# Will this change to a Trainium2 kernel pass its check?

The kernel runs 4 model parts in a row (aimv2, gmlpb, mamba370, rnnt) on the 8 cores of one Trainium2 chip. It is written with Tile and Bass and kept as a source tree under src/, which a build step joins into one file. The check builds it, runs it in the instruction-level simulator with the race detector on, and compares the outputs with a reference. The source before the change passes.

## The change

~~~diff
--- a/src/aimv2/front.py
+++ b/src/aimv2/front.py
@@ -126,5 +126,5 @@
             flips = [lambda sec, n=n, step=step: step(sec, self.s[n][:, 0:FREE], self.cs[n]) for n, step in enumerate(own)]
             self.rounds(SPLIT, ROWS + 2, Filler(flips))
 SPLIT = 8
-LAG = 3
+LAG = 2
 
--- a/src/common/stream.py
+++ b/src/common/stream.py
@@ -8,18 +8,39 @@
     def __init__(self, env):
         self.env = env
         self.sems = [env.tc.alloc_semaphore(f"load{n}") for n in range(RING)]
+        self.slots = [[env.tc.alloc_semaphore(f"piece{turn}{n}") for n in range(FLIGHT)] for turn in range(2)]
         self.count, self.gate = 0, None
     def hold(self, gate):
         self.gate = gate
+    def _begin(self, done):
+        section = self.env.tc.tile_critical(name=f"load{self.count}", done=done)
+        gate, self.count, self.gate = self.gate, self.count + 1, None
+        return section, gate
     def load(self, tile, *pairs):
-        env, sync, sem = self.env, self.env.nc.sync, self.sems[self.count % RING]
-        with env.tc.tile_critical(name=f"load{self.count}", done={(sem, 16 * len(pairs)): [tile]}):
-            if self.gate is not None:
-                sync.wait_ge(self.gate.sem, 1)
+        sync, sem = self.env.nc.sync, self.sems[self.count % RING]
+        section, gate = self._begin({(sem, 16 * len(pairs)): [tile]})
+        with section:
+            if gate is not None:
+                sync.wait_ge(gate.sem, 1)
             for out, in_ in pairs:
                 sync.dma_start(out=out, in_=in_).then_inc(sem, 16)
-        self.count, self.gate = self.count + 1, None
-        return tile
+    def load_gently(self, tile, pairs, flight=None):
+        sync, slots = self.env.nc.sync, self.slots[self.count % 2][: flight or FLIGHT]
+        counts = [len(range(n, len(pairs), len(slots))) for n in range(len(slots))]
+        section, gate = self._begin({(sem, 16 * n): [tile] for sem, n in zip(slots, counts) if n})
+        with section:
+            if gate is not None:
+                sync.wait_ge(gate.sem, 1)
+            for n, (out, in_) in enumerate(pairs):
+                sem, before = slots[n % len(slots)], n // len(slots)
+                if before:
+                    sync.wait_ge(sem, 16 * before)
+                sync.dma_start(out=out, in_=in_).then_inc(sem, 16)
+FLIGHT = 3
+def pieces(out, src, n):
+    k = out.shape[1]
+    edges = [k * i // n for i in range(n + 1)]
+    return [(out[:, lo:hi], src[:, lo:hi]) for lo, hi in zip(edges, edges[1:])]
 def tiles(ap, p=128):
     return ap.rearrange("(k p) m -> p k m", p=p)
 
--- a/src/gmlpb/weights.py
+++ b/src/gmlpb/weights.py
@@ -1,7 +1,7 @@
 from src.common import tokens
 from src.common.env import ALU, AXIS_X, BF16, F32
 from src.common.pe import flips, product
-from src.common.stream import tiles
+from src.common.stream import pieces, tiles
 from src.common.vectors import Columns, rows_of
 from src.gmlpb.config import DIM, FT, HALF, K, OWN, TOKENS, U, WIDE
 TILES = TOKENS // 128
@@ -17,7 +17,7 @@
     src = tiles(env.ins["gmlpb_w_in0"][:])
     if name == "out":
         w = env.keep("g.wout", [OWN, U, DIM], BF16)
-        env.stream.load(w, (w[:], tiles(env.ins["gmlpb_w_out0"][:], OWN)))
+        env.stream.load_gently(w, pieces(w[:], tiles(env.ins["gmlpb_w_out0"][:], OWN), 4))
     else:
         lo = {"side": HALF, "main": 0}[name]
         w = env.keep("g.w" + name, [128, K, HALF], BF16)
--- a/src/mamba370/leave.py
+++ b/src/mamba370/leave.py
@@ -2,21 +2,20 @@
 from src.common.norms import rstd_wide
 from src.common.pe import flips, matmul
 from src.common.section import Section
-from src.mamba370.config import DIM, INNER, KJ, KO, OWN
+from src.mamba370.config import DIM, INNER, KJ, OWN
 NJ = DIM // 128
 def tile(env, sec, j, f):
-    wo, got, ps, n = env["m.wo"], env[f"m.got{f}"], env.banks[1 + j // KJ], KO // 2
+    wo, got, ps = env[f"m.wo{f}"], env[f"m.got{f}"], env.banks[1 + j // KJ]
     out = ps[:, OWN * (j % KJ) : OWN * (j % KJ + 1)]
-    rows = [wo[(2 * r + f) // n][:, (2 * r + f) % n, 128 * j : 128 * (j + 1)] for r in range(8)]
-    calls = [matmul(out, rows[r], got[:, r, :], j % KJ + f + r == 0, f == 1 and r == 7, check=False) for r in range(8)]
-    sec.pe([sec.cell(got), *(sec.cell(w) for w in wo)], [sec.bank(ps)], calls)
+    calls = [matmul(out, wo[:, r, 128 * j : 128 * (j + 1)], got[:, r, :], j % KJ + f + r == 0, f == 1 and r == 7, check=False) for r in range(8)]
+    sec.pe([sec.cell(got), sec.cell(wo)], [sec.bank(ps)], calls)
 def add(env, sec, half):
     rstd, x, y, ps = env["m.rstd"], env["g.yT"], env["m.yT"], env.banks[1 + half]
     t = env.tile("m.t", [128, KJ, OWN], F32)
     cols = ps[:, 0 : KJ * OWN].rearrange("p (j t) -> p j t", j=KJ)
     sec.do("dve", [sec.bank(ps), sec.cell(rstd)], [sec.cell(t)], "tensor_tensor", out=t[:], in0=cols, in1=rstd[:].unsqueeze(1).to_broadcast([128, KJ, OWN]), op=ALU.mult)
     sec.do("dve", [sec.cell(t), sec.cell(x)], [sec.cell(y)], "tensor_tensor", out=y[:, KJ * half : KJ * (half + 1), :], in0=t[:], in1=x[:, :, 0:OWN], op=ALU.add)
-def project(env, gate):
+def project(env, gate, late):
     ones = env["c.ones"]
     env.keep("m.yT", [128, NJ, OWN], BF16)
     rstd = env.keep("m.rstd", [128, OWN], F32)
@@ -25,6 +24,9 @@
         for f in range(2):
             got, sq = env[f"m.got{f}"], env.tile("m.sq", [128, 8, OWN], BF16)
             sec.do("dve", [sec.cell(got)], [sec.cell(sq)], "tensor_tensor", out=sq[:], in0=got[:], in1=got[:], op=ALU.mult)
+            if f == 0:
+                for step in late:
+                    step(sec)
             tile(env, sec, 0, f)
             sec.pe([sec.cell(sq), sec.cell(ones)], [bank], [matmul(ps[:, 0:OWN], ones[:], sq[:, r, :], f + r == 0, f == 1 and r == 7) for r in range(8)])
             if f:
--- a/src/mamba370/plan.py
+++ b/src/mamba370/plan.py
@@ -10,8 +10,8 @@
     Buf("m.wze", KJ * VAL * 2, "a.down", "m.ssm"),
     Buf("m.wue", KJ * UCOLS * 2, "a.down", "m.ssm"),
     Buf("m.wdte", KJ * OWN_HEADS * 2, "a.down", "m.ssm"),
-    Buf("m.wo0", KO // 2 * DIM * 2, "a.down", "r.rec"),
-    Buf("m.wo1", KO // 2 * DIM * 2, "g.out", "r.rec"),
+    Buf("m.wo0", 8 * DIM * 2, "a.down", "r.rec"),
+    Buf("m.wo1", 8 * DIM * 2, "g.out", "r.rec"),
     Buf("m.cols", 64 * 4, "a.f0", "m.out"),
     Buf("m.cols.raw", 256, "a.f0", "a.f3"),
     Buf("m.conv", UT * TAPS * 256, "a.f2", "m.ssm"),
--- a/src/mamba370/weights.py
+++ b/src/mamba370/weights.py
@@ -1,9 +1,9 @@
 from concourse import bass
 from src.common.env import ACT, ALU, BF16, F32
 from src.common.pe import matmul
-from src.common.stream import tiles
+from src.common.stream import pieces, tiles
 from src.common.vectors import Columns, rows_of
-from src.mamba370.config import DIM, KJ, KO, OWN_HEADS, T, TAPS, UT, VAL, VT
+from src.mamba370.config import DIM, KJ, OWN_HEADS, T, TAPS, UT, VAL, VT
 FOLDED = (("m.wu", "m.wue", UT * 128), ("m.wz", "m.wze", VAL), ("m.wdt", "m.wdte", OWN_HEADS))
 def vectors(env):
     nc, ins, pid = env.nc, env.ins, env.pid
@@ -35,11 +35,13 @@
         w = env.keep(key, [128, 2 * KJ, n], BF16)
         env.stream.load(w, (w[:], tiles(ins["mamba370_" + name][:])))
     env.keep("m.conv", [128, UT, TAPS, 128], BF16)
-def load_out(env, half):
-    n = KO // 2
-    w = env.tile(f"m.wo{half}", [128, n, DIM], BF16)
-    env.stream.load(w, (w[:], tiles(env.ins["mamba370_w_o"][128 * n * half : 128 * n * (half + 1)])))
-    env.kept.setdefault("m.wo", []).append(w)
+def load_out(env, f):
+    w = env.keep(f"m.wo{f}", [128, 8, DIM], BF16)
+    src = env.ins["mamba370_w_o"][:].rearrange("(r f p) m -> f p r m", f=VT, p=128)[f]
+    if f:
+        env.stream.load_gently(w, pieces(w[:], src, 8))
+    else:
+        env.stream.load(w, (w[:], src))
 def diagonals(env):
     vec, table, ident = env["m.vec"], env["m.cols"], env["c.ident"]
     half, out = env.keep("m.halfg", [128, 2 * KJ], F32), env["m.conv"]
@@ -71,11 +73,9 @@
         for f in range(VT):
             sec.do("dve", [bank, sec.cell(ident)], [sec.cell(skips)], "tensor_scalar", out=skips[:, f, :], in0=ident[:], scalar1=ps[:, f : f + 1], scalar2=None, op0=ALU.mult)
     return [step]
-def gain(env, half):
-    table, g, n = env["m.cols"], env["m.vec"]["g_o"], KO // 2
-    wo = env["m.wo"][half]
-    def step(sec, k):
-        col = g[:, n * half + k : n * half + k + 1]
-        sec.do("dve", [sec.cell(table)], [sec.part(wo)], "tensor_scalar", out=wo[:, k, :], in0=wo[:, k, :], scalar1=col, scalar2=None, op0=ALU.mult)
-    return [lambda sec, k=k: step(sec, k) for k in range(n)]
+def gain(env, f):
+    table, g, wo = env["m.cols"], env["m.vec"]["g_o"], env[f"m.wo{f}"]
+    def step(sec, r):
+        sec.do("dve", [sec.cell(table)], [sec.part(wo)], "tensor_scalar", out=wo[:, r, :], in0=wo[:, r, :], scalar1=g[:, VT * r + f : VT * r + f + 1], scalar2=None, op0=ALU.mult)
+    return [lambda sec, r=r: step(sec, r) for r in range(8)]
 
--- a/src/rnnt/weights.py
+++ b/src/rnnt/weights.py
@@ -1,6 +1,6 @@
 from src.common.env import BF16
 from src.common.pe import flips
-from src.common.stream import tiles
+from src.common.stream import pieces, tiles
 from src.common.vectors import Columns, rows_of
 from src.rnnt.config import DIM, GATES, K, SEQS, U, UP
 BIAS = {"b_in": (0, GATES), "b_mup": (GATES, UP), "b_mdown": (GATES + UP, DIM), "b_o": (GATES + UP + DIM, DIM)}
@@ -23,5 +23,5 @@
     shapes = {"w_in": ("r.win", K, GATES), "w_back": ("r.wback", K, GATES), "w_o": ("r.wo", K, DIM), "w_mup": ("r.wup", K, UP), "w_mdown": ("r.wdown", U, DIM)}
     key, k, m = shapes[name]
     t = env.keep(key, [128, k, m], BF16)
-    env.stream.load(t, (t[:], tiles(env.ins["rnnt_" + name][:])))
+    env.stream.load_gently(t, pieces(t[:], tiles(env.ins["rnnt_" + name][:]), 8 if k > K else 4), 2 if name in ("w_mup", "w_mdown") else None)
 
--- a/src/schedule.py
+++ b/src/schedule.py
@@ -34,9 +34,9 @@
     norms.constants(env)
     consts.upper(env, 512)
     embed.columns(env)
-    loads.rows(env, 0, 4)
+    loads.rows(env, 0, 3)
     loads.qkv(env)
-    loads.rows(env, 4, 10)
+    loads.rows(env, 3, 10)
     loads.wo(env)
     loads.gate_up(env, 0, 0)
     loads.gate_up(env, 0, 1)
@@ -120,9 +120,9 @@
     for name in ("w_back", "w_in", "w_o"):
         rnnt_weights.load(env, name)
     gated.send(env["m.prod1"][:])
-    run_steps(env, "states", states + recur.opening(env) + mamba_weights.gain(env, 1), 3)
+    run_steps(env, "states", states + recur.opening(env), 3)
     arrived = Gate(env, "gated")
-    leave.project(env, arrived)
+    leave.project(env, arrived, mamba_weights.gain(env, 1))
     env.stream.hold(arrived)
     for name in ("w_mup", "w_mdown"):
         rnnt_weights.load(env, name)
~~~

## Review

The diff reorders loads, adds load_gently with semaphores shared by alternating turns, and moves the second w_o gain into leave.project. The hunks of src/schedule.py lie at lines 34 and 120. In what order are load_out and the other loads called up to line 101?

~~~text
$ cat -n src/schedule.py | sed -n '22,101p'
22	BUFS = SHARED + aimv2_plan.BUFS + gmlpb_plan.BUFS + mamba_plan.BUFS + rnnt_plan.BUFS
23	BANKS = aimv2_plan.BANKS
24	def run(tc, ins, outs):
25	    with ExitStack() as stack:
26	        env = Env(tc, ins, outs, Arena(tc, stack, STAGES, BUFS, BANKS))
27	        stack.enter_context(tc.manual_schedule())
28	        env.stream = Stream(env)
29	        layers(env)
30	def layers(env):
31	    env.nc.scalar.preload_act_table_set("natural_log_exp_and_others")
32	    consts.identity(env)
33	    consts.ones(env)
34	    norms.constants(env)
35	    consts.upper(env, 512)
36	    embed.columns(env)
37	    loads.rows(env, 0, 4)
38	    loads.qkv(env)
39	    loads.rows(env, 4, 10)
40	    loads.wo(env)
41	    loads.gate_up(env, 0, 0)
42	    loads.gate_up(env, 0, 1)
43	    embed.own_rows(env)
44	    permute = gmlpb_weights.load_positions(env)
45	    loads.gate_up(env, 1, 0)
46	    own = embed.own_steps(env)
47	    loads.gate_up(env, 1, 1)
48	    vectors = gmlpb_weights.vectors(env)
49	    loads.gate_up(env, 2, 0)
50	    loads.gate_up(env, 2, 1)
51	    attention = front.Front(env)
52	    attention.emit_embed()
53	    heads = embed.exchange(env, 0)
54	    attention.emit(Filler(permute))
55	    heads.send(env["a.mix0"][:])
56	    heads = embed.exchange(env, 1)
57	    attention.emit_rest(own)
58	    loads.gate_up(env, 3, 0)
59	    loads.gate_up(env, 3, 1)
60	    heads.send(env["a.mix1"][:])
61	    env.whole_banks()
62	    arrived = Gate(env, "heads")
63	    back.project(env, arrived, [env["a.vec"].step])
64	    env.stream.hold(arrived)
65	    for c in (4, 5):
66	        loads.gate_up(env, c, 0)
67	        loads.gate_up(env, c, 1)
68	    mamba_weights.vectors(env)
69	    for n in range(4):
70	        loads.down(env, n)
71	    side = inner.exchange(env)
72	    sums = gmlpb_weights.sums(env)
73	    first = Filler(vectors, gmlpb_weights.positions(env), sums[:2])
74	    back.hidden(env, env["a.chunks"], 0, 12, first)
75	    mamba_weights.load(env)
76	    taps, shift = mamba_weights.diagonals(env), gmlpb_weights.shift(env)
77	    second = Filler(sums[2:], [env["m.vec"].step], taps[:6], shift[:1], taps[6:10], shift[1:2], taps[10:14], shift[2:], taps[14:])
78	    back.hidden(env, env["a.chunks"], 12, 22, second)
79	    folds = Filler(mamba_weights.fold(env))
80	    for name in ("side", "main"):
81	        gmlpb_weights.load(env, name)
82	    mamba_weights.load_out(env, 0)
83	    back.down(env, 0, 2, folds)
84	    back.down(env, 2, 4, Filler())
85	    back.rows(env, 0, 0, 4, 0)
86	    inner.norm(env)
87	    back.down(env, 4, 6, Filler())
88	    inner.flip(env)
89	    back.down(env, 6, 8, Filler())
90	    inner.side(env)
91	    side.send(env["g.sent"][:].rearrange("p (s f) -> p s f", s=8))
92	    mixed = outer.exchange(env, 0)
93	    inner.main_half(env)
94	    run_steps(env, "small", folds.rest() + mamba_weights.small(env), 18)
95	    arrived = Gate(env, "side")
96	    outer.mix(env, 0, arrived)
97	    env.stream.hold(arrived)
98	    gmlpb_weights.load(env, "out")
99	    mixed.send(env["g.mixed0"][:])
100	    mixed = outer.exchange(env, 1)
101	    outer.mix(env, 1)
~~~

Lines 22 to 101 show load_out(env, 0) at line 82 and gmlpb_weights.load "out" at line 98 behind the hold at 97; rows, qkv and wo loads run at 37 to 40. Where in the rest of src/schedule.py do load_out(env, 1), the gains, the rnnt loads and the project call stand?

~~~text
$ cat -n src/schedule.py | sed -n '98,160p'
98	    gmlpb_weights.load(env, "out")
99	    mixed.send(env["g.mixed0"][:])
100	    mixed = outer.exchange(env, 1)
101	    outer.mix(env, 1)
102	    mixed.send(env["g.mixed1"][:])
103	    rows = enter.exchange(env)
104	    run_steps(env, "gain", mamba_weights.gain(env, 0), 9)
105	    back.rows(env, 0, 4, 8, 0)
106	    back.rows(env, 1, 0, 8, 1)
107	    outer.project(env)
108	    states = rnnt_weights.vectors(env)
109	    enter.norm(env)
110	    rows.send(env["m.own"][:].rearrange("p k t -> p (k t)"))
111	    gated = mixer.exchange(env, 0)
112	    outer.rows(env)
113	    arrived = Gate(env, "rows")
114	    heads = core.first(env, arrived, 12)
115	    gated.send(env["m.prod0"][:])
116	    gated = mixer.exchange(env, 1)
117	    core.last(env, *heads)
118	    env.stream.hold(arrived)
119	    mamba_weights.load_out(env, 1)
120	    for name in ("w_back", "w_in", "w_o"):
121	        rnnt_weights.load(env, name)
122	    gated.send(env["m.prod1"][:])
123	    run_steps(env, "states", states + recur.opening(env) + mamba_weights.gain(env, 1), 3)
124	    arrived = Gate(env, "gated")
125	    leave.project(env, arrived)
126	    env.stream.hold(arrived)
127	    for name in ("w_mup", "w_mdown"):
128	        rnnt_weights.load(env, name)
129	    emit.store(env)
130	    Store(env, 1).send([(env["g.y"][:], 0, ("grid", "tail", "b"))])
131	    recur.run(env, Filler(leave.rest(env)))
132	    Store(env, 2).send([(env["m.y"][:], 0, ("grid", "tail"))])
133	    y3 = Store(env, 3)
134	    rnnt_head.head(env)
135	    y3.send([(env["r.y"][:], 0, ("grid",))])
136	def run_steps(env, name, steps, warming):
137	    with Section(env, name) as sec:
138	        for step in steps:
139	            step(sec)
140	        warm(env, sec, warming)
~~~

Line 119 calls load_out(env, 1), 120 and 127 load five rnnt weights, and lines 123 and 125 hold the gain and project. Those gentle loads reuse slots by count parity, and wait_ge there takes 16 * before. Where does lib/concourse define tile_critical and its done argument?

~~~text
$ grep -rnE 'def tile_critical|done_sem|\bdone\b' lib/concourse
(library or docs, not printed)
~~~

The grep placed tile_critical at lib/concourse/tile_rust.pyi lines 849 to 854, with done a map from (semaphore, count) to a list of AP. Does its text say whether a count is absolute or relative, and what clears a semaphore that a later section uses again?

~~~text
$ cat -n lib/concourse/tile_rust.pyi | sed -n '845,924p'
(library or docs, not printed)
~~~

Lines 845 to 924 give signatures and no words on counts or clearing, so that question stays open. The docs may state it: does docs/ say how a done count is measured?

~~~text
$ grep -rnE 'done=|done count|tile_critical\(' docs
(library or docs, not printed)
~~~

The grep pointed to docs/trainium-docs/programming-models/02-tile.md line 147: a done value counts from the section's entry, so a semaphore can be shared. Load_gently waits inside its body for 16 times before. What does the page say of waits in the body and of two sections on one semaphore?

~~~text
$ cat -n docs/trainium-docs/programming-models/02-tile.md | sed -n '116,164p'
(library or docs, not printed)
~~~

Lines 147 and 157 of that page count done values from entry and, for a semaphore listed in done, add the entry count to the body's wait_ge and hold an increment until the earlier section's count is reached. Open hazards: order of the moved DVE gains against PE reads of m.wo1, LAG, the Sync waits, empty pieces. How does Section, imported by the diffed leave.py, order cell against part?

~~~text
$ cat -n src/common/section.py | sed -n '1,80p'
1	LANES = 2
2	ENGINES = {"pe": "tensor", "act": "scalar", "dve": "vector", "pool": "gpsimd", "sp": "sync"}
3	class Cell:
4	    def __init__(self, tile, bank=False):
5	        self.tile, self.bank = tile, bank
6	        self.wrote = None
7	        self.readers = {}
8	class Section:
9	    def __init__(self, env, name):
10	        self.env, self.name = env, name
11	        env.sections += 1
12	        self.lane = env.sections % LANES
13	        self.eng, self.sem, self.count = {}, {}, {}
14	        self.seen = {}
15	        self.cells, self.whole = [], {}
16	        self.done = {}
17	    def engine(self, e):
18	        if e not in self.eng:
19	            self.eng[e] = getattr(self.env.nc, ENGINES[e])
20	            key = (e, self.lane)
21	            if key not in self.env.lanes:
22	                self.env.lanes[key] = self.env.tc.alloc_semaphore(f"steps_{e}{self.lane}")
23	            self.sem[e], self.count[e] = self.env.lanes[key], 0
24	        return self.eng[e]
25	    def __enter__(self):
26	        self.guard = self.env.tc.tile_critical(name=self.name, done=self.done)
27	        self.guard.__enter__()
28	        return self
29	    def __exit__(self, *error):
30	        if error[0] is None:
31	            last = {}
32	            for c in self.cells:
33	                for e, n in (*c.readers.items(), *([c.wrote] if c.wrote else [])):
34	                    key = (id(c.tile), e)
35	                    last[key] = (max(n, last.get(key, (0, None))[0]), c.tile)
36	            for e in self.eng:
37	                self.done.setdefault((self.sem[e], self.count[e]), [])
38	            for (_, e), (n, tile) in last.items():
39	                self.done.setdefault((self.sem[e], n), []).append(tile)
40	        return self.guard.__exit__(*error)
41	    def part(self, tile):
42	        self.cells.append(Cell(tile))
43	        return self.cells[-1]
44	    def parts(self, tile, n):
45	        return [self.part(tile) for _ in range(n)]
46	    def cell(self, tile):
47	        return self._one(tile, False)
48	    def bank(self, tile):
49	        return self._one(tile, True)
50	    def bank_part(self, tile):
51	        self.cells.append(Cell(tile, bank=True))
52	        return self.cells[-1]
53	    def _one(self, tile, bank):
54	        if id(tile) not in self.whole:
55	            self.cells.append(Cell(tile, bank))
56	            self.whole[id(tile)] = self.cells[-1]
57	        return self.whole[id(tile)]
58	    def _wait(self, e, other, count):
59	        if self.seen.get((e, other), 0) < count:
60	            self.eng[e].wait_ge(self.sem[other], count)
61	            self.seen[e, other] = count
62	    def _waits(self, e, reads, writes):
63	        need = {}
64	        for c in (*reads, *writes):
65	            if c.wrote and (c.wrote[0] != e or e != "pe"):
66	                need[c.wrote[0]] = max(need.get(c.wrote[0], 0), c.wrote[1])
67	        for c in (*writes, *(c for c in reads if c.bank)):
68	            for other, n in c.readers.items():
69	                if other != e:
70	                    need[other] = max(need.get(other, 0), n)
71	        for other, n in need.items():
72	            self._wait(e, other, n)
73	    def _note(self, e, reads, writes):
74	        self.count[e] += 1
75	        for c in reads:
76	            c.readers[e] = self.count[e]
77	        for c in writes:
78	            c.wrote, c.readers = (e, self.count[e]), {}
79	    def do(self, e, reads, writes, call, *more, **args):
80	        engine = self.engine(e)
~~~

Section lines 41 to 57 give part() a fresh Cell outside self.whole, while cell() returns the one in it; _waits at 62 to 72 follows a Cell's own wrote. The moved gains write m.wo1 through part and PE reads it through cell. Does any other wait in project, src/mamba370/leave.py, stand between them?

~~~text
$ cat -n src/mamba370/leave.py | sed -n '1,58p'
1	from src.common.env import ALU, BF16, F32
2	from src.common.norms import rstd_wide
3	from src.common.pe import flips, matmul
4	from src.common.section import Section
5	from src.mamba370.config import DIM, INNER, KJ, KO, OWN
6	NJ = DIM // 128
7	def tile(env, sec, j, f):
8	    wo, got, ps, n = env["m.wo"], env[f"m.got{f}"], env.banks[1 + j // KJ], KO // 2
9	    out = ps[:, OWN * (j % KJ) : OWN * (j % KJ + 1)]
10	    rows = [wo[(2 * r + f) // n][:, (2 * r + f) % n, 128 * j : 128 * (j + 1)] for r in range(8)]
11	    calls = [matmul(out, rows[r], got[:, r, :], j % KJ + f + r == 0, f == 1 and r == 7, check=False) for r in range(8)]
12	    sec.pe([sec.cell(got), *(sec.cell(w) for w in wo)], [sec.bank(ps)], calls)
13	def add(env, sec, half):
14	    rstd, x, y, ps = env["m.rstd"], env["g.yT"], env["m.yT"], env.banks[1 + half]
15	    t = env.tile("m.t", [128, KJ, OWN], F32)
16	    cols = ps[:, 0 : KJ * OWN].rearrange("p (j t) -> p j t", j=KJ)
17	    sec.do("dve", [sec.bank(ps), sec.cell(rstd)], [sec.cell(t)], "tensor_tensor", out=t[:], in0=cols, in1=rstd[:].unsqueeze(1).to_broadcast([128, KJ, OWN]), op=ALU.mult)
18	    sec.do("dve", [sec.cell(t), sec.cell(x)], [sec.cell(y)], "tensor_tensor", out=y[:, KJ * half : KJ * (half + 1), :], in0=t[:], in1=x[:, :, 0:OWN], op=ALU.add)
19	def project(env, gate):
20	    ones = env["c.ones"]
21	    env.keep("m.yT", [128, NJ, OWN], BF16)
22	    rstd = env.keep("m.rstd", [128, OWN], F32)
23	    with Section(env, "mleave") as sec:
24	        ps, bank = env.banks[0], sec.bank(env.banks[0])
25	        for f in range(2):
26	            got, sq = env[f"m.got{f}"], env.tile("m.sq", [128, 8, OWN], BF16)
27	            sec.do("dve", [sec.cell(got)], [sec.cell(sq)], "tensor_tensor", out=sq[:], in0=got[:], in1=got[:], op=ALU.mult)
28	            tile(env, sec, 0, f)
29	            sec.pe([sec.cell(sq), sec.cell(ones)], [bank], [matmul(ps[:, 0:OWN], ones[:], sq[:, r, :], f + r == 0, f == 1 and r == 7) for r in range(8)])
30	            if f:
31	                gate.open(sec, "pe")
32	                rstd_wide(env, sec, rstd[:], ps[:, 0:OWN], INNER, bank, sec.cell(rstd))
33	            for j in range(1, KJ):
34	                tile(env, sec, j, f)
35	        add(env, sec, 0)
36	def rest(env):
37	    y, ident, out = env["m.yT"], env["c.ident"], env.keep("m.y", [OWN, DIM], BF16)
38	    def rows(sec, half):
39	        ps, js = env.banks[1 + half], range(KJ * half, KJ * (half + 1))
40	        tr = ps[0:OWN].bitcast(BF16)[:, 0 : 128 * KJ].rearrange("p (j d) -> p j d", j=KJ)
41	        sec.pe([sec.cell(y), sec.cell(ident)], [sec.bank(ps)], flips([tr[:, j - js[0], :] for j in js], [y[:, j, :] for j in js], ident[:]))
42	        sec.do("act", [sec.bank(ps)], [sec.part(out)], "copy", out=out[:, 128 * js[0] : 128 * (js[0] + KJ)].rearrange("p (j d) -> p j d", j=KJ), in_=tr)
43	    halves = [lambda sec, j=j, f=f: tile(env, sec, j, f) for f in range(2) for j in range(KJ, NJ)]
44	    return [lambda sec: rows(sec, 0)] + halves + [lambda sec: add(env, sec, 1), lambda sec: rows(sec, 1)]
~~~

In leave.py PE runs tile(0, f) at line 28 before the product at 29 that reads m.sq, so no m.sq wait precedes tile(0, 1) in its own turn of the loop. Section line 81 on stays unread. Do pe and do there call _waits with those Cells, or add some order between part and cell?

~~~text
$ cat -n src/common/section.py | sed -n '79,135p'
79	    def do(self, e, reads, writes, call, *more, **args):
80	        engine = self.engine(e)
81	        self._waits(e, reads, writes)
82	        ins = getattr(engine, call)(*more, **args)
83	        ins.then_inc(self.sem[e], 1)
84	        self._note(e, reads, writes)
85	        return ins
86	    def pe(self, reads, writes, calls):
87	        engine = self.engine("pe")
88	        self._waits("pe", reads, writes)
89	        for call, more, args in calls:
90	            ins = getattr(engine, call)(*more, **args)
91	        ins.then_inc(self.sem["pe"], 1)
92	        self._note("pe", reads, writes)
~~~

Lines 79 to 92 show do and pe calling _waits with exactly the Cells passed, so nothing there joins part to cell. The diff also lowers LAG at src/aimv2/front.py line 129. Which loop uses LAG there, and what does a lag of 2 change in the order of waits or bank use?

~~~text
$ cat -n src/aimv2/front.py | sed -n '50,129p'
50	        pairs = [(h[:, k, :], w[:, k, :]) if which == 2 else (w[:, k, :], h[:, k, :]) for k in range(K)]
51	        self.sec.pe([*self.cws, self.ch[i]], [cps], product(out, pairs))
52	    def evacuate(self, which, g, ps, cps, e):
53	        at, n = FREE * g, WIDTHS[g]
54	        ps = ps[:, 0:n]
55	        if which == 2:
56	            self.copy(e, [cps], [self.cv[g]], self.v[:, 4 * g : 4 * g + n // 128, :], ps.rearrange("p (b e) -> p b e", e=128))
57	        elif which == 1:
58	            self.copy(e, [cps], [self.ck[g]], self.k[:, at : at + n], ps)
59	        elif e == "act":
60	            self.sec.do(e, [cps], [self.cq[g]], "mul", out=self.q[:, at : at + n], in_=ps, mul=SCALE)
61	        else:
62	            self.sec.do(e, [cps], [self.cq[g]], "tensor_scalar", out=self.q[:, at : at + n], in0=ps, scalar1=SCALE, scalar2=None, op0=ALU.mult)
63	    def group(self, which, g, ps, cps, e):
64	        for i in range(4 * g, 4 * g + WIDTHS[g] // 128):
65	            self.project(which, i, ps, cps)
66	        self.evacuate(which, g, ps, cps, e)
67	    def thirds(self):
68	        third = lambda n, g: self.s[n][:, FREE * g : FREE * (g + 1)]
69	        keys = [(third(0, 0), self.cs[0]), (third(0, 1), self.cs[0]), (third(0, 2), self.cs2[0])]
70	        return keys, (third(1, 0), self.cs[1]), [(third(1, 1), self.cs[1]), (third(1, 2), self.cs2[1]), (third(1, 0), self.cs[1])]
71	    def emit_embed(self):
72	        with Section(self.env, "embed") as self.sec:
73	            self.cells(self.sec)
74	            keys, queries, values = self.thirds()
75	            self.warm()
76	            for i in range(3):
77	                self.square(i)
78	            self.scale(0)
79	            for i in range(ROWS):
80	                if i + 1 < ROWS:
81	                    self.scale(i + 1)
82	                self.flip(i)
83	                if i + 3 < ROWS:
84	                    self.square(i + 3)
85	                self.keep(i)
86	                if i == LAG - 1:
87	                    self.fold()
88	                if i >= LAG:
89	                    self.embed(i - LAG, keys, queries, values)
90	            for i in range(ROWS - LAG, ROWS - 2):
91	                self.embed(i, keys, queries, values)
92	            for i in (ROWS - 2, ROWS - 1):
93	                self.project(1, i, *keys[2])
94	            for g, e in enumerate(("act", "dve", "act")):
95	                self.evacuate(1, g, *keys[g], e)
96	    def embed(self, i, keys, queries, values):
97	        self.project(1, i, *keys[i // 4])
98	        if i < 4:
99	            self.project(0, i, *queries)
100	        self.project(2, i, *values[i // 4])
101	        if i == 3:
102	            self.evacuate(0, 0, *queries, "act")
103	            self.evacuate(2, 0, *values[0], "dve")
104	    def emit(self, filler):
105	        with Section(self.env, "front") as self.sec:
106	            self.cells(self.sec)
107	            _, _, values = self.thirds()
108	            self.scores(0)
109	            self.evacuate(2, 1, *values[1], "act")
110	            for i in (ROWS - 2, ROWS - 1):
111	                self.project(2, i, *values[2])
112	            self.evacuate(2, 2, *values[2], "act")
113	            self.top(0)
114	            self.scores(1)
115	            self.exp(0)
116	            self.group(0, 1, self.t[1], self.ct[1], "act")
117	            self.top(1)
118	            self.exp(1)
119	            self.divide(0)
120	            self.scores(2)
121	            self.group(0, 2, self.t[0], self.ct[0], "dve")
122	            self.rounds(0, SPLIT, filler)
123	    def emit_rest(self, own):
124	        with Section(self.env, "front2") as self.sec:
125	            Attend.cells(self, self.sec)
126	            flips = [lambda sec, n=n, step=step: step(sec, self.s[n][:, 0:FREE], self.cs[n]) for n, step in enumerate(own)]
127	            self.rounds(SPLIT, ROWS + 2, Filler(flips))
128	SPLIT = 8
129	LAG = 3
~~~

With LAG 2, lines 88 to 93 of front.py still run embed up to ROWS - 3, before the projections at 92; embed comes after keep of its row. Still open: tile sizes and whether a piece can be empty. What values have the config constants that plan.py and pieces use, and RING in stream.py?

~~~text
$ grep -rnE '^[A-Z_, ]*\b(KO|KJ|VT|U|K|UP|DIM|OWN|INNER|RING|ROWS)\b[A-Z_, ]* = |Buf\("(m\.wo|r\.w|g\.wout)' src
src/aimv2/config.py:1:TOKENS, DIM, HEADS, HEAD, HIDDEN = 1280, 1024, 8, 128, 2816
src/aimv2/config.py:2:K = DIM // 128
src/aimv2/config.py:3:ROWS = TOKENS // 128
src/common/tokens.py:6:OWN = A + B + C
src/common/stream.py:1:RING = 12
src/gmlpb/config.py:1:TOKENS, DIM, WIDE, HALF = 768, 512, 3072, 1536
src/gmlpb/config.py:2:K = DIM // 128
src/gmlpb/config.py:3:OWN = 96
src/gmlpb/config.py:6:U = HALF // OWN
src/gmlpb/plan.py:6:    Buf("g.wout", U * DIM * 2, "g.in", "g.out"),
src/mamba370/config.py:1:TOKENS, HALF, DIM = 512, 512, 1024
src/mamba370/config.py:5:VT = VAL // 128
src/mamba370/config.py:7:INNER = 2048
src/mamba370/config.py:8:KJ = HALF // 128
src/mamba370/config.py:9:KO = INNER // 128
src/mamba370/config.py:12:OWN = 64
src/mamba370/plan.py:13:    Buf("m.wo0", KO // 2 * DIM * 2, "a.down", "r.rec"),
src/mamba370/plan.py:14:    Buf("m.wo1", KO // 2 * DIM * 2, "g.out", "r.rec"),
src/rnnt/config.py:1:DIM, GATES, UP = 512, 1536, 2048
src/rnnt/config.py:3:ROWS = STEPS * SEQS
src/rnnt/config.py:4:K = DIM // 128
src/rnnt/config.py:6:U = UP // 128
src/rnnt/plan.py:4:    Buf("r.win", K * GATES * 2, "g.out", "r.rec"),
src/rnnt/plan.py:5:    Buf("r.wback", K * GATES * 2, "g.out", "r.rec"),
src/rnnt/plan.py:6:    Buf("r.wo", K * DIM * 2, "g.out", "r.head"),
src/rnnt/plan.py:7:    Buf("r.wup", K * UP * 2, "g.out", "r.head"),
src/rnnt/plan.py:8:    Buf("r.wdown", U * DIM * 2, "g.out", "r.head"),
~~~

The grep gives KO 16, so 8 * DIM * 2 equals the old m.wo sizes, and U 16 and K 4 leave no piece empty at 4 or 8 pieces. Still open: the hold on Sync and whether a gate adds a PE wait on DVE. Where are Gate, its semaphore and its open defined, and who else uses them?

~~~text
$ grep -rnE 'class Gate|gate\.open|\.open\(|gate\.sem|self\.sem = |Gate\(env|def open|def keep|stream\.hold' src
src/aimv2/front.py:40:    def keep(self, i):
src/aimv2/back.py:31:                gate.open(sec, "pe")
src/schedule.py:62:    arrived = Gate(env, "heads")
src/schedule.py:64:    env.stream.hold(arrived)
src/schedule.py:95:    arrived = Gate(env, "side")
src/schedule.py:97:    env.stream.hold(arrived)
src/schedule.py:113:    arrived = Gate(env, "rows")
src/schedule.py:118:    env.stream.hold(arrived)
src/schedule.py:124:    arrived = Gate(env, "gated")
src/schedule.py:126:    env.stream.hold(arrived)
src/common/stream.py:2:class Gate:
src/common/stream.py:4:        self.sem = env.tc.alloc_semaphore(f"gate_{name}")
src/common/stream.py:5:    def open(self, sec, engine):
src/common/stream.py:18:                sync.wait_ge(self.gate.sem, 1)
src/common/env.py:35:    def keep(self, name, shape, dtype):
src/gmlpb/outer.py:19:                gate.open(sec, "pe")
src/mamba370/core.py:18:        gate.open(sec, "pe")
src/mamba370/project.py:53:    def keep(self, f, ps, bank, e):
src/mamba370/leave.py:31:                gate.open(sec, "pe")
src/rnnt/recur.py:7:def opening(env):
~~~

The grep gave one semaphore per Gate and gate.open at leave.py line 31, after both products at lines 28 and 29 of turn f = 1, so it cannot guard tile(0, 1). It did not print open's body. The Part cells of the moved gains stay unseen by PE. What does the check report for the changed kernel?

## Verdict

1. The change moves the eight m.wo1 gains (DVE, in place) from section "states" (schedule.py 123) into project's section "mleave", in turn f = 0 after the DVE multiply that writes m.sq.
2. Before, gains and PE readers were in different sections, and with done= Tile holds later code depending on how a body used a listed tile until that tile's value is reached (02-tile.md 153). Between the instructions of one body Tile adds no waits (118).
3. The gains write through sec.part(wo), a fresh Cell (section.py 41 to 43). tile reads through sec.cell(wo), another Cell (53 to 57) with wrote None. _waits (62 to 72) follows a Cell's own wrote, and pe and do (79 to 92) add nothing.
4. DVE order is square 0, eight gains, square 1. PE's wait for square 0 precedes the gains in count. tile(0, 1) (leave.py 28) comes before the wait for square 1 (29); gate.open (31) is later. PE may read m.wo1 while DVE scales it. This weighs most and likely fires.
5. Slots: done counts from entry, body waits get the entry count, increments wait for the previous section (147, 157): closed. Pieces: K 4 and U 16 leave none empty. Size: KO 16, so 8 * DIM * 2 is unchanged.
6. LAG 2: front.py 88 to 93 still embeds rows 0 to ROWS - 3 after their keep, and the second turn of s[1] comes after line 102: closed.
7. Still open: Sync blocked by in-body waits, and the body of Gate.open. A deadlock there is less likely than the race.

Forecast: data race.

## The check

~~~text
tile_stack_aimv2_gmlpb_mamba370_rnnt.py: 41 modules, 1921 lines
E   concourse.bass_interp.WorkerRaceCondition: Worker process crashed during simulation: 1 (exit code 1), 2 (exit code 1), 3 (exit code 1), 4 (exit code 1), 6 (exit code 1), 8 (exit code 1)
E   Worker 1 raised bass_rust.RaceCondition: Single-core race (core 0)
E   READ(m_wo1_3754) without proper synchronization with prior op WRITE(m_wo1_3754) which is DVE instruction #304, but this READ is only synchronized with DVE instructions through #303.
E   Prior Instruction I-3850 : DVE TensorScalarPtr wait:S[piece00]>=48 out=[dt.bfloat16@m_wo1_3754_set:[[8192, 128], [1, 1024]]] in=[dt.bfloat16@m_wo1_3754_set:[[8192, 128], [1, 1024]], dt.float32@m_cols_1730_set+9:[[40, 128], [1, 1]]] op0=AluOpType.mult reverse0=False op1=AluOpType.bypass reverse1=False apply_transpose=False is_tensor_scalar_addr=False is_scalar_tensor_tensor=False is_tensor_tensor_scan=False negate_second_output=False  update:S[steps_dve0]++1 layer=timed_kernel
E   Current Instruction I-3901 :  PE Matmult wait:S[DMAHOSTGEN3_88]>=64 out=[dt.float32@b1_1353_set:[[512, 128], [1, 64]]] in=[dt.bfloat16@m_got1_3713_set:[[512, 128], [1, 64]], dt.bfloat16@m_wo1_3754_set:[[8192, 128], [1, 128]]] start_tensor_calc=False stop_tensor_calc=False tile_size=(128, 128) tile_position=(0, 0)  layer=timed_kernel
E   Prior WRITE AP: PhysicalAccessPattern(ap=[[8192, 128], [1, 1024]], offset=0, dtype=dt.bfloat16, dynamic_ap_info=None, memref='m_wo1_3754', memsetref='m_wo1_3754_set', shape_register=None, bass_ap=None)
E   Current READ AP: PhysicalAccessPattern(ap=[[8192, 128], [1, 128]], offset=0, dtype=dt.bfloat16, dynamic_ap_info=None, memref='m_wo1_3754', memsetref='m_wo1_3754_set', shape_register=None, bass_ap=None)
E   Shadow view of prior WRITE:1821
E   Shadow view of current READ:326
E   Prior Instruction Traceback:
E     File "test_sim_stack_aimv2_gmlpb_mamba370_rnnt.py", line 1161, in test_tile_stack_aimv2_gmlpb_mamba370_rnnt
E       _rtest()
E     File "test_sim_stack_aimv2_gmlpb_mamba370_rnnt.py", line 867, in test_tile_stack_aimv2_gmlpb_mamba370_rnnt
E       _ret = tile_stack_aimv2_gmlpb_mamba370_rnnt_kernel(tc, ins, outs)
E     File "src/main.py:19, in tile_stack_aimv2_gmlpb_mamba370_rnnt_kernel
E       schedule__run(tc, ins, outs)
E     File "src/schedule.py:29, in schedule__run
E       schedule__layers(env)
E     File "src/schedule.py:125, in schedule__layers
E       mamba370_leave__project(env, arrived, mamba370_weights__gain(env, 1))
E     File "src/mamba370/leave.py:29, in mamba370_leave__project
E       step(sec)
E     File "src/mamba370/weights.py:80, in <lambda>
E       return [lambda sec, r=r: step(sec, r) for r in range(8)]
E     File "src/mamba370/weights.py:79, in step
E       sec.do("dve", [sec.cell(table)], [sec.part(wo)], "tensor_scalar", out=wo[:, r, :], in0=wo[:, r, :], scalar1=g[:, mamba370_config__VT * r + f : mamba370_config__VT * r + f + 1], scalar2=None, op0=common_env__ALU.mult)
E     File "src/common/section.py:82, in do
E       ins = getattr(engine, call)(*more, **args)
E   Current Instruction Traceback:
E     File "test_sim_stack_aimv2_gmlpb_mamba370_rnnt.py", line 1161, in test_tile_stack_aimv2_gmlpb_mamba370_rnnt
E       _rtest()
E     File "test_sim_stack_aimv2_gmlpb_mamba370_rnnt.py", line 867, in test_tile_stack_aimv2_gmlpb_mamba370_rnnt
E       _ret = tile_stack_aimv2_gmlpb_mamba370_rnnt_kernel(tc, ins, outs)
E     File "src/main.py:19, in tile_stack_aimv2_gmlpb_mamba370_rnnt_kernel
E       schedule__run(tc, ins, outs)
E     File "src/schedule.py:29, in schedule__run
E       schedule__layers(env)
E     File "src/schedule.py:125, in schedule__layers
E       mamba370_leave__project(env, arrived, mamba370_weights__gain(env, 1))
E     File "src/mamba370/leave.py:30, in mamba370_leave__project
...
E     File "src/common/section.py:90, in pe
E       ins = getattr(engine, call)(*more, **args)
E   caused by RuntimeError: in instruction I-3901: OpDebugInfo(OpDebugInfoData { op_name: None, tensorizer_id: None, filename: Some("tile_stack_aimv2_gmlpb_mamba370_rnnt.py"), lineno: Some(206), bass_funcname: Some("common_section__Section.pe"), kernel_name: Some("test_tile_stack_aimv2_gmlpb_mamba370_rnnt:timed_kernel"), 
E   (The other workers' errors are in this exception's `raised`, and on stderr.)
1 failed
~~~

## Finding the cause

The check named a race on m_wo1 between a DVE gain, weights.py line 79, and a PE read through leave.py line 30, synchronized through DVE #303 where the write is #304. What do weights.py lines 36 to 81 look like now, and which step of gain is last in DVE order?

~~~text
$ cat -n src/mamba370/weights.py | sed -n '36,81p'
36	        env.stream.load(w, (w[:], tiles(ins["mamba370_" + name][:])))
37	    env.keep("m.conv", [128, UT, TAPS, 128], BF16)
38	def load_out(env, f):
39	    w = env.keep(f"m.wo{f}", [128, 8, DIM], BF16)
40	    src = env.ins["mamba370_w_o"][:].rearrange("(r f p) m -> f p r m", f=VT, p=128)[f]
41	    if f:
42	        env.stream.load_gently(w, pieces(w[:], src, 8))
43	    else:
44	        env.stream.load(w, (w[:], src))
45	def diagonals(env):
46	    vec, table, ident = env["m.vec"], env["m.cols"], env["c.ident"]
47	    half, out = env.keep("m.halfg", [128, 2 * KJ], F32), env["m.conv"]
48	    def halve(sec):
49	        sec.do("dve", [sec.cell(table)], [sec.cell(half)], "tensor_scalar", out=half[:], in0=vec["g_a"], scalar1=0.5, scalar2=None, op0=ALU.mult)
50	    def diagonal(sec, f, j):
51	        tap = vec[f"val{j}"][:, f : f + 1] if f < VT else vec[f"pg{j}"][:, f - VT : f - VT + 1]
52	        sec.do("dve", [sec.cell(ident), sec.cell(table)], [sec.part(out)], "tensor_scalar", out=out[:, f, j, :], in0=ident[:], scalar1=tap, scalar2=None, op0=ALU.mult)
53	    return [halve] + [lambda sec, f=f, j=j: diagonal(sec, f, j) for f in range(UT) for j in range(TAPS)]
54	def fold(env):
55	    table = env["m.cols"]
56	    tmps = [env.tile("m.wtmp", [128, UT * 128], F32) for _ in range(2)]
57	    outs = {dst: env.keep(dst, [128, KJ, n], BF16) for _, dst, n in FOLDED}
58	    def add(sec, src, dst, n, j):
59	        w, out, whole = env[src], outs[dst], tmps[j % 2]
60	        g, cg = (env["m.halfg"], sec.cell(env["m.halfg"])) if src == "m.wz" else (env["m.vec"]["g_a"], sec.cell(table))
61	        t = whole[:, 0:n]
62	        sec.do("dve", [sec.cell(w), cg], [sec.cell(whole)], "tensor_scalar", out=t, in0=w[:, KJ + j, :], scalar1=g[:, KJ + j : KJ + j + 1], scalar2=None, op0=ALU.mult)
63	        sec.do("dve", [sec.cell(w), sec.cell(whole)], [sec.part(out)], "scalar_tensor_tensor", out=out[:, j, :], in0=w[:, j, :], scalar=g[:, j : j + 1], in1=t, op0=ALU.mult, op1=ALU.add)
64	    return [lambda sec, a=a, b=b, n=n, j=j: add(sec, a, b, n, j) for a, b, n in FOLDED for j in range(KJ)]
65	def small(env):
66	    out, skips = env.keep("m.a", [128, OWN_HEADS], F32), env.keep("m.dskip", [128, VT, 128], BF16)
67	    raw, half, skip, ident = env["m.araw"], env["m.half"], env["m.skipr"], env["c.ident"]
68	    def step(sec):
69	        sec.do("act", [sec.cell(raw)], [sec.cell(out)], "activation", out=out[:], in_=raw[:], func=ACT.Exp)
70	        sec.do("dve", [], [sec.cell(out)], "tensor_scalar", out=out[:], in0=out[:], scalar1=-1.0, scalar2=None, op0=ALU.mult)
71	        ps, bank = env.banks[7], sec.bank(env.banks[7])
72	        sec.pe([sec.cell(half), sec.cell(skip)], [bank], [matmul(ps[:, 0:VT], half[:], skip[:], True, True)])
73	        for f in range(VT):
74	            sec.do("dve", [bank, sec.cell(ident)], [sec.cell(skips)], "tensor_scalar", out=skips[:, f, :], in0=ident[:], scalar1=ps[:, f : f + 1], scalar2=None, op0=ALU.mult)
75	    return [step]
76	def gain(env, f):
77	    table, g, wo = env["m.cols"], env["m.vec"]["g_o"], env[f"m.wo{f}"]
78	    def step(sec, r):
79	        sec.do("dve", [sec.cell(table)], [sec.part(wo)], "tensor_scalar", out=wo[:, r, :], in0=wo[:, r, :], scalar1=g[:, VT * r + f : VT * r + f + 1], scalar2=None, op0=ALU.mult)
80	    return [lambda sec, r=r: step(sec, r) for r in range(8)]
~~~

The same race report places the PE read through leave.py line 30 and the gain at line 29. In the changed file, which Cells does tile pass to sec.pe, and do the calls of the late steps stand before every tile(0, 1) read in the emitted order?

~~~text
$ cat -n src/mamba370/leave.py | sed -n '6,46p'
6	NJ = DIM // 128
7	def tile(env, sec, j, f):
8	    wo, got, ps = env[f"m.wo{f}"], env[f"m.got{f}"], env.banks[1 + j // KJ]
9	    out = ps[:, OWN * (j % KJ) : OWN * (j % KJ + 1)]
10	    calls = [matmul(out, wo[:, r, 128 * j : 128 * (j + 1)], got[:, r, :], j % KJ + f + r == 0, f == 1 and r == 7, check=False) for r in range(8)]
11	    sec.pe([sec.cell(got), sec.cell(wo)], [sec.bank(ps)], calls)
12	def add(env, sec, half):
13	    rstd, x, y, ps = env["m.rstd"], env["g.yT"], env["m.yT"], env.banks[1 + half]
14	    t = env.tile("m.t", [128, KJ, OWN], F32)
15	    cols = ps[:, 0 : KJ * OWN].rearrange("p (j t) -> p j t", j=KJ)
16	    sec.do("dve", [sec.bank(ps), sec.cell(rstd)], [sec.cell(t)], "tensor_tensor", out=t[:], in0=cols, in1=rstd[:].unsqueeze(1).to_broadcast([128, KJ, OWN]), op=ALU.mult)
17	    sec.do("dve", [sec.cell(t), sec.cell(x)], [sec.cell(y)], "tensor_tensor", out=y[:, KJ * half : KJ * (half + 1), :], in0=t[:], in1=x[:, :, 0:OWN], op=ALU.add)
18	def project(env, gate, late):
19	    ones = env["c.ones"]
20	    env.keep("m.yT", [128, NJ, OWN], BF16)
21	    rstd = env.keep("m.rstd", [128, OWN], F32)
22	    with Section(env, "mleave") as sec:
23	        ps, bank = env.banks[0], sec.bank(env.banks[0])
24	        for f in range(2):
25	            got, sq = env[f"m.got{f}"], env.tile("m.sq", [128, 8, OWN], BF16)
26	            sec.do("dve", [sec.cell(got)], [sec.cell(sq)], "tensor_tensor", out=sq[:], in0=got[:], in1=got[:], op=ALU.mult)
27	            if f == 0:
28	                for step in late:
29	                    step(sec)
30	            tile(env, sec, 0, f)
31	            sec.pe([sec.cell(sq), sec.cell(ones)], [bank], [matmul(ps[:, 0:OWN], ones[:], sq[:, r, :], f + r == 0, f == 1 and r == 7) for r in range(8)])
32	            if f:
33	                gate.open(sec, "pe")
34	                rstd_wide(env, sec, rstd[:], ps[:, 0:OWN], INNER, bank, sec.cell(rstd))
35	            for j in range(1, KJ):
36	                tile(env, sec, j, f)
37	        add(env, sec, 0)
38	def rest(env):
39	    y, ident, out = env["m.yT"], env["c.ident"], env.keep("m.y", [OWN, DIM], BF16)
40	    def rows(sec, half):
41	        ps, js = env.banks[1 + half], range(KJ * half, KJ * (half + 1))
42	        tr = ps[0:OWN].bitcast(BF16)[:, 0 : 128 * KJ].rearrange("p (j d) -> p j d", j=KJ)
43	        sec.pe([sec.cell(y), sec.cell(ident)], [sec.bank(ps)], flips([tr[:, j - js[0], :] for j in js], [y[:, j, :] for j in js], ident[:]))
44	        sec.do("act", [sec.bank(ps)], [sec.part(out)], "copy", out=out[:, 128 * js[0] : 128 * (js[0] + KJ)].rearrange("p (j d) -> p j d", j=KJ), in_=tr)
45	    halves = [lambda sec, j=j, f=f: tile(env, sec, j, f) for f in range(2) for j in range(KJ, NJ)]
46	    return [lambda sec: rows(sec, 0)] + halves + [lambda sec: add(env, sec, 1), lambda sec: rows(sec, 1)]
~~~

Weights.py line 79 is where gain passes a part Cell for each r, and r = 7 is the last DVE step. Leave.py lines 28 to 30 place the eight steps before tile(0, 0), and line 11 reads through sec.cell(wo). Does recording the last step in that shared Cell order PE after all eight gains?

The message names a PE Matmult reading m_wo1 (leave.py line 30) against DVE TensorScalarPtr #304 (weights.py line 79), with PE synchronized through #303. The change moved gain(env, 1) from section "states" to leave.project lines 27 to 29, in the same section "mleave" as its first PE readers, tile(0, 1) to tile(3, 1). Each gain writes through sec.part(wo), a fresh Cell (section.py 41 to 43); tile reads sec.cell(wo) (leave.py 11), whose wrote is None, so _waits asks for no DVE count. The one DVE wait that _waits gives PE in "mleave" before tile(0, 1) is for square 0, count 1; the gains are counts 2 to 9. If step r = 7 writes the shared Cell, its wrote is DVE count 9, and PE waits for 9 increments, hence for all eight gains.

~~~diff
--- a/src/mamba370/weights.py
+++ b/src/mamba370/weights.py
@@ -76,6 +76,7 @@
 def gain(env, f):
     table, g, wo = env["m.cols"], env["m.vec"]["g_o"], env[f"m.wo{f}"]
     def step(sec, r):
-        sec.do("dve", [sec.cell(table)], [sec.part(wo)], "tensor_scalar", out=wo[:, r, :], in0=wo[:, r, :], scalar1=g[:, VT * r + f : VT * r + f + 1], scalar2=None, op0=ALU.mult)
+        out = sec.cell(wo) if r == 7 else sec.part(wo)
+        sec.do("dve", [sec.cell(table)], [out], "tensor_scalar", out=wo[:, r, :], in0=wo[:, r, :], scalar1=g[:, VT * r + f : VT * r + f + 1], scalar2=None, op0=ALU.mult)
     return [lambda sec, r=r: step(sec, r) for r in range(8)]
 
~~~

The race on m_wo1 should be gone, since PE waits for DVE count 9 before tile(0, 1), while tile(0, 0) to tile(3, 0) still run beside the gains. The check likely passes; a further fault in the gentle loads is the remaining risk.

~~~text
tile_stack_aimv2_gmlpb_mamba370_rnnt.py: 41 modules, 1922 lines
Relative error of output 0 in the simulator: 3.250e-03
Relative error of output 1 in the simulator: 5.164e-03
Relative error of output 2 in the simulator: 6.909e-03
Relative error of output 3 in the simulator: 8.131e-03
1 passed
~~~

## Why

The change moved the eight DVE gains on m.wo1 from section "states" into "mleave" (leave.project), where PE also reads that tile from tile(0, 1) on. Each gain wrote through sec.part(wo), a fresh Cell in section.py, while tile read through sec.cell(wo), whose wrote stayed None. _waits therefore asked PE for no gain's count, and the check raised RaceCondition on m_wo1: a PE read synchronized through DVE #303, against the write #304. Recording the gain of r = 7 in the shared Cell was the sole edit of the next run, which passed.

To carry away: here, gains on m.wo1 raced when they shared a section with its first PE readers and were recorded in part Cells alone; gains in an earlier section, or with the last one recorded in the readers' Cell, held.

Read before the verdict: src/schedule.py:22-101, src/schedule.py:98-160, lib/concourse/tile_rust.pyi:845-924, docs/trainium-docs/programming-models/02-tile.md:116-164, src/common/section.py:1-80, src/mamba370/leave.py:1-58, src/common/section.py:79-135, src/aimv2/front.py:50-129.
